# Will this change to a Trainium2 kernel pass its check?

The kernel runs 3 model parts in a row (opt350, modernb, gemma1b) on the 8 cores of one Trainium2 chip. It is written with Tile and Bass and kept as a source tree under src/, which a build step joins into one file. The check builds it, runs it in the instruction-level simulator with the race detector on, and compares the outputs with a reference. The source before the change passes.

## The change

~~~diff
--- a/src/common/exchange.py
+++ b/src/common/exchange.py
@@ -2,10 +2,17 @@
 from concourse.libnrt import CoreAddress, get_dma_mask_from_physical, logical_to_physical_core_id
 from src.common.base import CORES, GROUPS
 CORES_OF_NODE = 128
+POINTS = ("o_mix0", "o_x100", "o_mix1")
 class Exchange:
     def __init__(self, ctx, names, outs):
-        self.tc, self.names, self.sent, self.stream = ctx.tc, names, {}, ctx.stream
+        self.tc, self.names, self.sent, self.stream, self.arena, self.ctx = ctx.tc, names, {}, ctx.stream, ctx.arena, ctx
         self.outs = outs
+        if "o_mix0" in names:
+            self.names = names = names + [f"dbg{n}{r}" for n in range(3) for r in range(8)]
+            self.outs = outs + [ctx.arena("dbg")[:]]
+            ctx.tc.nc.gpsimd.memset(ctx.arena("dbg")[:], 0.0)
+            ctx.tc.nc.gpsimd.memset(ctx.arena("dbg_src")[:], 0.0)
+            self.dram = ctx.tc.nc.dram_tensor("dbg_dram", [24, 64], mybir.dt.bfloat16)
     def open(self, stack):
         outs = [out for out in self.outs]
         self.cc = stack.enter_context(self.tc.collective(replica_groups=GROUPS, shared_outs=outs, sems=len(self.names)))
@@ -28,8 +35,26 @@
                 senders = (logical_to_physical_core_id(arm.logical + r, arm.node_id_4) for r in range(CORES))
                 total = sum(get_dma_mask_from_physical(sender, root).bit_count() for sender in senders)
                 self.cc.wait_inc(sem, total * len(parts), acquire=[slot(r) for slot, _ in parts for r in range(CORES)])
+    def debug(self, name):
+        tc, nc, n = self.tc, self.tc.nc, POINTS.index(name)
+        slot = lambda r: self.arena("dbg")[8 * n + r : 8 * n + r + 1]
+        for arm in tc.SwitchCoreId([mybir.EngineType.Pool], n=CORES_OF_NODE):
+            rank = arm.logical % CORES
+            root = logical_to_physical_core_id(arm.logical - rank, arm.node_id_4)
+            to = CoreAddress.from_physical(root)
+            mask = get_dma_mask_from_physical(arm.pa.phys, root)
+            self.cc.remote_dma(slot(rank), self.arena("dbg_src")[:1], remote_sem=self.sems[f"dbg{n}{rank}"], pid=to.pnc, routing_id=to.rid, dma_engine_mask=mask)
+            if rank == 0:
+                for r in range(CORES):
+                    sender = logical_to_physical_core_id(arm.logical + r, arm.node_id_4)
+                    self.cc.wait_inc(self.sems[f"dbg{n}{r}"], get_dma_mask_from_physical(sender, root).bit_count(), acquire=[slot(r)])
+        with tc.If(self.ctx.consts.pid == 0):
+            for r in (0, 1, 2, 3, 4, 5, 6, 7):
+                nc.sync.dma_start(out=self.dram[8 * n + r : 8 * n + r + 1, :], in_=slot(r))
     def arrive(self, name):
         total, outs = self.sent.pop(name)
+        if name in POINTS:
+            self.debug(name)
         self.cc.wait_inc(self.sems[name], total, acquire=outs)
         self.stream.sent(name)
 
--- a/src/opt350/plan.py
+++ b/src/opt350/plan.py
@@ -7,6 +7,7 @@
     "opt350_w_up": (None, EIGHT), "opt350_b_up": (EIGHT,), "opt350_w_down": (EIGHT, None),
 }
 BUFS = [
+    Buf("dbg", (24, 64), BF16, "o_qkv0", "o_sum1"), Buf("dbg_src", (1, 64), BF16, "o_qkv0", "o_sum1"),
     Buf("core_number", (128, 1), U32, "o_load", "o_qkv0"),
     Buf("core", (128, 1), F32, "o_qkv0", "windows"),
     *(Buf(f"own_gap{n}", (128, tiles, 4, n), F32, "o_load", "o_qkv0") for n, tiles in ((16, 4), (8, 2))),
~~~

## Review

The diff adds a debug exchange in src/common/exchange.py that is called from arrive for the names o_mix0, o_x100 and o_mix1. This look reads the whole of that file as it stands before the change. How are semaphores, sent counts and outputs set up, and what does each wait stand on?

~~~text
$ cat -n src/common/exchange.py | sed -n '1,60p'
1	from concourse import mybir
2	from concourse.libnrt import CoreAddress, get_dma_mask_from_physical, logical_to_physical_core_id
3	from src.common.base import CORES, GROUPS
4	CORES_OF_NODE = 128
5	class Exchange:
6	    def __init__(self, ctx, names, outs):
7	        self.tc, self.names, self.sent, self.stream = ctx.tc, names, {}, ctx.stream
8	        self.outs = outs
9	    def open(self, stack):
10	        outs = [out for out in self.outs]
11	        self.cc = stack.enter_context(self.tc.collective(replica_groups=GROUPS, shared_outs=outs, sems=len(self.names)))
12	        self.sems = dict(zip(self.names, self.cc.sems))
13	    def send(self, name, out, in_, *, gather=None, scatter=None, sizes=None):
14	        inc = self.cc.remote_dma_broadcast_einops(out, in_, remote_sem=self.sems[name], repeat=gather, rearrange=scatter, sizes=sizes)
15	        self.stream.last_send = next(i.name for i in reversed(list(self.tc.nc.all_instructions())) if "Broadcast" in type(i).__name__)
16	        total, outs = self.sent.get(name, (0, []))
17	        self.sent[name] = (total + inc, outs + [out])
18	    def collect(self, name, parts):
19	        sem, tc = self.sems[name], self.tc
20	        for arm in tc.SwitchCoreId([mybir.EngineType.Pool], n=CORES_OF_NODE):
21	            rank = arm.logical % CORES
22	            root = logical_to_physical_core_id(arm.logical - rank, arm.node_id_4)
23	            to = CoreAddress.from_physical(root)
24	            mask = get_dma_mask_from_physical(arm.pa.phys, root)
25	            for slot, in_ in parts:
26	                self.cc.remote_dma(slot(rank), in_, remote_sem=sem, pid=to.pnc, routing_id=to.rid, dma_engine_mask=mask)
27	            if rank == 0:
28	                senders = (logical_to_physical_core_id(arm.logical + r, arm.node_id_4) for r in range(CORES))
29	                total = sum(get_dma_mask_from_physical(sender, root).bit_count() for sender in senders)
30	                self.cc.wait_inc(sem, total * len(parts), acquire=[slot(r) for slot, _ in parts for r in range(CORES)])
31	    def arrive(self, name):
32	        total, outs = self.sent.pop(name)
33	        self.cc.wait_inc(self.sems[name], total, acquire=outs)
34	        self.stream.sent(name)
~~~

The file showed one semaphore per name at lines 11 and 12, a total from sent at line 32, and one wait_inc at line 33; collect at lines 18 to 30 sends to the root in SwitchCoreId arms, as the added debug does, but on one semaphore with one wait. The names o_mix0, o_x100 and o_mix1 come from the diff. Where are Exchange, arrive, collect and these points used, and where is the arena defined?

~~~text
$ grep -rnE 'Exchange\(|\.arrive\(|\.collect\(|\.send\(|\.open\(|o_mix0|o_mix1|o_x100|def arena|arena =|dbg|consts\.pid|tc\.If|class (Arena|Buf|Stream)' src
src/opt350/proj.py:8:    ctx.exchange.arrive(f"o_mix{b.i}")
src/opt350/proj.py:42:        ctx.exchange.send(f"o_x1{i}{at}", A(name)[:], x1T[:, piece], gather="R p k t -> S p R k t")
src/opt350/proj.py:43:        ctx.exchange.arrive(f"o_x1{i}{at}")
src/opt350/plan.py:28:    Buf("o_mixT", (128, T), BF16, "o_attn0", "o_mix1"),
src/opt350/plan.py:29:    Buf("o_wo", (128, D), BF16, "o_load", "o_mix1"),
src/opt350/finish.py:26:    ctx.exchange.collect("y0", parts)
src/opt350/finish.py:31:    with ctx.tc.If(ctx.consts.pid == 0):
src/opt350/attention.py:81:            ctx.exchange.send(f"o_mix{b.i}", mixR[:, g, cols], part[:], scatter="R (S r) c -> S (R r) c", sizes=dict(S=8))
src/opt350/ffn.py:37:        ctx.exchange.send(f"o_part{b.i}", partR[:, g], part[:], scatter="R (S r) c -> S (R r) c", sizes=dict(S=8))
src/opt350/ffn.py:38:    ctx.exchange.arrive(f"o_part{b.i}")
src/gemma1b/finish.py:9:    ctx.exchange.collect("g_parts", [(lambda r, j=j: place(j, r), part[32 * j : 32 * j + TOK]) for j in range(len(SPLIT))])
src/gemma1b/ffn.py:9:        ctx.exchange.send("g_mix", mixR[32 * b : 32 * b + 32], m[32 * b : 32 * b + HEADS], gather="R j c -> S (R j) c")
src/gemma1b/ffn.py:10:    ctx.exchange.arrive("g_mix")
src/gemma1b/qkv.py:43:    ctx.exchange.send("g_qkv", A("g_rows")[:], cols[:], scatter="R (S b) c -> S (R b) c", sizes=dict(S=8))
src/gemma1b/qkv.py:44:    ctx.exchange.arrive("g_qkv")
src/modernb/finish.py:13:    ctx.exchange.collect("y1", parts)
src/modernb/finish.py:16:    with ctx.tc.If(ctx.consts.pid == 0):
src/modernb/keys.py:10:    ctx.exchange.send("m_keys0", A("m_yall")[:], out[:], gather="R v c -> S (R v) c")
src/modernb/keys.py:22:    ctx.exchange.send(name, ctx.arena(f"m_all{s.name}")[:64], flat, gather="R p f -> S p R f")
src/modernb/keys.py:23:    ctx.exchange.arrive(name)
src/schedule.py:34:    ("m_load_f", "o_sum0 m_norm0 m_qkv0 m_keys0", "o_attn1b o_mix1 o_proj1 o_gather1", "g_tables"),
src/schedule.py:52:TURNS = {"o_ffn0": ("o_attn1b", "o_mix1"), "m_proj0": ("m_attn1",)}
src/schedule.py:55:    "o_mix0": "| o_wup o_wdown", "o_x100": "| m_wq m_wk m_wv", "o_part0": "| m_wgate", "o_x110": "| m_wo g_raw", "m_keys0": "| m_wup m_wdown g_wqkv g_k",
src/schedule.py:79:        "o_mix1": lambda: [attend1c(), proj.exchange_mix(ctx, B1)],
src/schedule.py:124:    names = ["o_mix0", "o_x100", "o_part0", "m_keys0", "o_mix1", "o_x110", "o_part1"]
src/schedule.py:125:    return Exchange(ctx, names, outs)
src/schedule.py:130:    return Exchange(ctx, ["g_qkv", "g_mix", "m_keys1", "g_parts", "y0", "y1"], outs)
src/schedule.py:145:    ctx.exchange.open(ctx.collective)
src/schedule.py:165:    arena = Arena(tc, opt_plan.BUFS + m_plan.BUFS + g_plan.BUFS, PHASE_OF)
src/schedule.py:166:    arena.open(stack)
src/schedule.py:177:        ctx.exchange.open(ctx.collective)
src/schedule.py:184:        ctx.lanes.ready["fast"] = START + FLIGHTS["o_mix0"]
src/common/arena.py:9:class Buf:
src/common/arena.py:68:class Arena:
src/common/stream.py:16:class Stream:
src/common/lanes.py:11:FLIGHTS = {"o_mix0": 7.0, "o_gather0": 7.0, "o_mix1": 7.0, "o_ffn0": 7.5, "o_gather1": 10.0, "m_keys0": 8.0, "o_ffn1": 10.0, "g_qkv": 8.0, "g_swap": 7.5, "m_q1": 9.0}
src/common/lanes.py:58:        self.real, self.arena = nc, arena
src/common/lanes.py:95:        meter, arena = self.ctx.nc, self.ctx.arena
src/common/lanes.py:126:        arena = self.ctx.arena
src/common/consts.py:5:        self.ctx, self.nc, self.arena = ctx, ctx.nc.real, ctx.arena
~~~

Exchange is built at src/schedule.py:125 and 130, opened at 145 and 177, and the arena opens at 166; proj.py:8 and 43 call arrive. This look follows the grep to the schedule. Is the memset before the collective opens?

~~~text
$ cat -n src/schedule.py | sed -n '112,191p'
112	        "switch": lambda: [switch(ctx)],
113	        "m_proj0": lambda: [m_ffn.project(ctx, SET0)],
114	        "m_hid0": lambda: [m_ffn.hidden(ctx, SET0, ("any", "turn"))],
115	        "m_hid1": lambda: [m_ffn.hidden(ctx, SET1)],
116	        "m_ffn": lambda: [m_ffn.ffn(ctx), m_finish.send_y1(ctx)],
117	        "m_proj1": lambda: [m_ffn.project(ctx, SET1)],
118	        "m_out": lambda: [m_finish.store_y1(ctx)],
119	    }
120	def opt_exchanges(ctx):
121	    A = ctx.arena
122	    outs = [A(f"o_{n}{b.i}")[:] for n in ("mixR", "partR") for b in BLOCKS] + [A(name)[:] for b in BLOCKS for name in b.pieces]
123	    outs += [A("m_all0")[:64]] + [A(n)[:] for n in ("m_vall0", "m_yall")]
124	    names = ["o_mix0", "o_x100", "o_part0", "m_keys0", "o_mix1", "o_x110", "o_part1"]
125	    return Exchange(ctx, names, outs)
126	def last_exchanges(ctx):
127	    A, ctx.y0, ctx.y1 = ctx.arena, finish.y0_buffer(ctx), m_finish.y1_buffer(ctx)
128	    ctx.nc.real.gpsimd.memset(A("g_parts")[:], 0.0)
129	    outs = [A("m_all1")[:64]] + [A(n)[:] for n in ("m_vall1", "g_rows", "g_mixR", "g_parts")] + [ctx.y0[:, :], ctx.y1[:, :]]
130	    return Exchange(ctx, ["g_qkv", "g_mix", "m_keys1", "g_parts", "y0", "y1"], outs)
131	IDENTITY, START = 0.6, 16.0
132	def room():
133	    yield FREE
134	def norm_and_rows(ctx):
135	    norm = m_qkv.norm(ctx, SET0)
136	    yield from islice(norm, 2)
137	    yield from m_keys.send_fast_rows(ctx)
138	    yield from norm
139	def behind(ctx, stage):
140	    ctx.stream.sent(stage)
141	    yield FREE
142	def switch(ctx):
143	    ctx.collective.close()
144	    ctx.exchange = last_exchanges(ctx)
145	    ctx.exchange.open(ctx.collective)
146	    yield FREE
147	def first_loads(ctx):
148	    ctx.consts = Consts(ctx)
149	    load.load_x(ctx)
150	    load_table(ctx, COMMON_SET)
151	    ctx.consts.core_number()
152	    load.load_rest_of_x(ctx)
153	    load.load_wo(ctx)
154	    load.load_rows(ctx)
155	    m_tables.load_rope(ctx)
156	    load.queue_ffn(ctx)
157	    g_load.load_vectors(ctx)
158	    ctx.consts.core_register()
159	    ctx.consts.own_gaps()
160	    m_tables.picks(ctx)
161	    m_tables.gaps(ctx)
162	    m_load.queue(ctx)
163	    g_load.queue(ctx)
164	def run(tc, ins, outs, stack):
165	    arena = Arena(tc, opt_plan.BUFS + m_plan.BUFS + g_plan.BUFS, PHASE_OF)
166	    arena.open(stack)
167	    ctx = SimpleNamespace(tc=tc, nc=Meter(tc.nc, arena), ins=ins, outs=outs, arena=arena, m={})
168	    ctx.stream, ctx.lanes = Stream(ctx, LOADS), Lanes(ctx)
169	    ctx.pipeline = [Steps(ctx), Pipeline(ctx, "main")]
170	    make = stages(ctx)
171	    order = lambda lane: [(name, whole(make[name])) for row in PHASES for name in row[lane].split()]
172	    with ordered(tc), ExitStack() as ctx.collective:
173	        first_loads(ctx)
174	        arena.traced |= {"o_load"}
175	        arena.now = PHASE_OF["o_qkv0"]
176	        ctx.exchange = opt_exchanges(ctx)
177	        ctx.exchange.open(ctx.collective)
178	        ctx.consts.own_rows()
179	        main = order(2)
180	        start, main = main[:2], main[2:]
181	        ctx.lanes.at_least(IDENTITY)
182	        ctx.lanes.run({"fast": [], "main": start, "side": []}, REQUIRES)
183	        ctx.lanes.at_least(START)
184	        ctx.lanes.ready["fast"] = START + FLIGHTS["o_mix0"]
185	        ctx.lanes.run({"fast": order(1), "main": main, "side": order(3)}, REQUIRES, TURNS, BACK)
186	        assert not ctx.stream.queue, list(ctx.stream.queue)
187	def whole(make):
188	    for gen in make():
189	        yield from gen
~~~

The grep showed src/common/arena.py:9 and 68 as the place of Buf and Arena. The diff adds two Buf entries with phases o_qkv0 to o_sum1, while the memsets run in the constructor. How does Arena place buffers?

~~~text
$ cat -n src/common/arena.py | sed -n '1,80p'
1	import random
2	from dataclasses import dataclass, replace
3	from concourse import bass
4	from src.common.base import BANK_F32, BF16, F32, U32
5	SBUF_BYTES = 189 * 1024
6	ALIGN = 64
7	MAIN_BANKS = 4
8	@dataclass(frozen=True)
9	class Buf:
10	    name: str
11	    shape: tuple
12	    dtype: object
13	    born: str
14	    dies: str
15	    over: str = ""
16	    at: int = 0
17	    @property
18	    def bytes(self):
19	        size = {BF16: 2, F32: 4, U32: 4}[self.dtype]
20	        for n in self.shape[1:]:
21	            size *= n
22	        return -(-size // ALIGN) * ALIGN
23	def pack(order, life):
24	    placed = []
25	    for b in order:
26	        lo, hi = life[b.name]
27	        offset = 0
28	        for start, end in sorted((o, o + q.bytes) for q, o in placed if life[q.name][0] <= hi and lo <= life[q.name][1]):
29	            if offset + b.bytes <= start:
30	                break
31	            offset = max(offset, end)
32	        placed.append((b, offset))
33	    return placed, max(o + b.bytes for b, o in placed)
34	def place(bufs, phase_of, limit=SBUF_BYTES, tries=800):
35	    every, bufs = bufs, [b for b in bufs if not b.over]
36	    life = {b.name: (phase_of[b.born], phase_of[b.dies]) for b in bufs}
37	    assert len(life) == len(bufs), "two buffers have one name"
38	    named = {b.name: b for b in bufs}
39	    glued = {b.over: [named[name] for name in b.over.split()] for b in every if b.over}
40	    for over, below in glued.items():
41	        size, above = sum(q.bytes for q in below), [b for b in every if b.over == over]
42	        assert all(b.at + b.bytes <= size for b in above), over
43	        span = min(life[q.name][0] for q in below), max(phase_of[b.dies] for b in above)
44	        life |= {q.name: span for q in below}
45	        if len(below) > 1:
46	            bufs = [q for q in bufs if q not in below] + [replace(below[0], shape=(1, size // 2), dtype=BF16)]
47	    assert all(lo <= hi for lo, hi in life.values()), [n for n, (lo, hi) in life.items() if lo > hi]
48	    order = sorted(bufs, key=lambda b: (-b.bytes, life[b.name]))
49	    best, top = pack(order, life)
50	    used = [sum(b.bytes for b in bufs if life[b.name][0] <= i <= life[b.name][1]) for i in range(max(phase_of.values()) + 1)]
51	    rng = random.Random(1)
52	    for _ in range(tries):
53	        if top == max(used):
54	            break
55	        new = list(order)
56	        for _ in range(rng.choice((1, 1, 2, 3))):
57	            new.insert(rng.randrange(len(new)), new.pop(rng.randrange(min(len(new), 40))))
58	        placed, height = pack(new, life)
59	        if height <= top:
60	            order, best, top = new, placed, height
61	    assert top <= limit, f"the plan needs {top} bytes of a partition, {limit} are there; live in each phase: {used}"
62	    offsets = {b.name: o for b, o in best}
63	    for over, below in glued.items():
64	        for q, next_one in zip(below, below[1:]):
65	            offsets[next_one.name] = offsets[q.name] + q.bytes
66	        offsets |= {b.name: offsets[below[0].name] + b.at for b in every if b.over == over}
67	    return offsets, top
68	class Arena:
69	    def __init__(self, tc, bufs, phase_of):
70	        self.tc = tc
71	        self.bufs = {b.name: b for b in bufs}
72	        self.offsets, self.top = place(bufs, phase_of)
73	        self.phase_of, self.now, self.lane = phase_of, 0, "main"
74	        self.tiles, self.consts, self.turns, self.traced = {}, {}, {}, set()
75	        self.bank_order, self.unread, self.held, self.bank_count = list(range(MAIN_BANKS)), set(), set(), {}
76	        self.fast_turn = 4
77	        self.fast_rests, self.quiet = True, [0.0] * 8
78	        self.before = {b.name: [q.name for q in bufs if self.shares(b, q) and phase_of[q.dies] <= phase_of[b.born] and q.dies != b.born] for b in bufs}
79	    def shares(self, b, q):
80	        at, to = self.offsets[b.name], self.offsets[q.name]
~~~

The schedule memsets dbg in the constructor at line 176 before open at 177, at arena.now of o_qkv0, and src/common/arena.py:28 gives bytes by live phases on every partition. Open hazards are: dbg bytes shared with another live tile, 24 more semaphores beyond a limit, a wait met by other increments, a block in the sync engine's If, and the remote-write order. Where does the library define collective, remote_dma, wait_inc and the semaphore limit?

~~~text
$ grep -rnE 'def (collective|remote_dma\w*|wait_inc|SwitchCoreId|If|alloc_semaphore\w*|dram_tensor|remote_\w+)\b|class \w*Collective|shared_outs' lib/concourse
(library or docs, not printed)
~~~

The search pointed to lib/concourse/tile.py, with the collective class at 603, the wait at 727 and the broadcast send at 952. This look reads the wait and what follows. What does it execute itself, and how does it order the acquired tiles?

~~~text
$ cat -n lib/concourse/tile.py | sed -n '700,779p'
(library or docs, not printed)
~~~

The single-peer send of src/common/exchange.py:26 is also the send that the diff adds.

~~~text
$ cat -n lib/concourse/tile.py | sed -n '780,859p'
(library or docs, not printed)
~~~

The wait's text in lib/concourse/tile.py:727-782 showed that a wait on one of the block's own semaphores without block_collective executes nothing itself. The semaphore limit is not shown. Since src/common/exchange.py:15 sets last_send on the stream and line 34 calls its sent, what does src/common/stream.py order by it, now that a switch lies between?

~~~text
$ cat -n src/common/stream.py | sed -n '1,75p'
1	from concourse import mybir
2	from src.common.base import P
3	from src.common.lanes import At, columns
4	RUN, GENTLE = 1152, 256
5	RING = 8
6	RATE = 0.25e6
7	ISSUE = 0.45
8	START = 2.0
9	def split(cols, most):
10	    return next(r for r in range(min(most, cols), 0, -1) if cols % r == 0)
11	def matrix(out, src, rows=P, most=RUN):
12	    cols = src.shape[1]
13	    r = split(cols, most)
14	    view = src.rearrange("(k p) c -> p k c", p=rows)
15	    return [(out[:, :, at : at + r], view[:, :, at : at + r]) for at in range(0, cols, r)]
16	class Stream:
17	    def __init__(self, ctx, behind):
18	        self.ctx, self.n, self.arrival, self.queue, self.behind = ctx, 0, {}, {}, behind
19	        self.issued, self.done = 0.0, START
20	        self.ring, self.last_send = [ctx.tc.alloc_semaphore(f"stream{i}") for i in range(RING)], None
21	    def load(self, name, transfers, engine=None, after=None):
22	        ctx, sem = self.ctx, self.ring[self.n % RING]
23	        self.n += 1
24	        engine = engine or ctx.nc.sync
25	        size = sum(columns(out) for out, _ in transfers) * transfers[0][0].shape[0] * 2
26	        self.issued = max(self.issued, ctx.nc.busy["tensor"])
27	        self.done = self.arrival[name] = max(self.done + size / RATE, self.issued + START + max(size / RATE, ISSUE * len(transfers)))
28	        self.issued += ISSUE * len(transfers)
29	        with ctx.tc.tile_critical(name=f"load_{name}", done={(sem, 16 * len(transfers)): [ctx.arena(name)[:]]}):
30	            if after is not None:
31	                section = ctx.tc.active_crit_inst
32	                info = mybir.DependencyInfo(mybir.DependencyClass.Sync, mybir.DependencyReason.DATA)
33	                ctx.tc.add_manual_dep(section, after, info, reason="pace of the weight stream")
34	            for out, in_ in transfers:
35	                engine.dma_start(out=out, in_=in_).then_inc(sem, 16)
36	    def later(self, name, make):
37	        self.queue[name] = make
38	    def sent(self, exchange):
39	        arena, after = self.ctx.arena, self.ctx.nc.last_of[self.ctx.arena.lane].ins.name
40	        for name in self.behind.get(exchange, "").split():
41	            if name == "|":
42	                after = self.last_send
43	                continue
44	            here, arena.now = arena.now, arena.phase_of[arena.bufs[name].born]
45	            self.load(name, self.queue.pop(name)(), after=after)
46	            arena.now = here
47	    def need(self, *names):
48	        assert not any(name in self.queue for name in names), f"{names} are needed before schedule.LOADS starts them"
49	        return At(max(self.arrival[name] for name in names))
~~~

The earlier grep named src/opt350/attention.py:81 as the send of o_mix and src/opt350/proj.py:8 as its arrive. What does attention.py do around line 81, on which engine is the source part written, and is there a transpose?

~~~text
$ cat -n src/opt350/attention.py | sed -n '40,90p'
40	            total[i] = A.work("o_total", [128, HEADS], F32, bufs=4)
41	        p[u] = p0[:, 128 * (ends[u] - i - 1) : 128 * ends[u]] if few else A.slot("o_p1")
42	        softmax(ctx, scores(ctx, i, h), p[u], total[i][:, h : h + 1])
43	    def second(u):
44	        i, _ = units[u]
45	        ps = A.bank([128, TT, 128], BF16, tag=turn)
46	        for j in range(i + 1):
47	            nc.tensor.transpose(ps[:, j], p[u][:, j * 128 : (j + 1) * 128], ident[:])
48	        pt[u] = pt0[:, ends[u] - i - 1 : ends[u]] if few else A.slot("o_pt1")
49	        copy(ctx, pt[u][:, : i + 1], ps[:, : i + 1])
50	    def third(u):
51	        i, h = units[u]
52	        if h == 0:
53	            mix[i] = A.bank([128, HEADS, HD], tag=meet)
54	        accumulate(nc, mix[i][:, h], [(pt[u][:, j], v[:, j, h * HD : (h + 1) * HD]) for j in range(i + 1)])
55	        if h == 0:
56	            return
57	        rec = A.work("o_rec", [128, HEADS], F32)
58	        nc.vector.reciprocal(out=rec[:], in_=total[i][:])
59	        mix[i] = (mix[i], A.work("o_m", [128, HEADS, HD], BF16))
60	        nc.vector.tensor_tensor(out=mix[i][1][:], in0=mix[i][0][:], in1=rec[:].unsqueeze(2).to_broadcast([128, HEADS, HD]), op=ALU.mult)
61	    def fourth(u):
62	        i, h = units[u]
63	        if h == 1:
64	            mt = A.bank([128, 128], BF16, tag="turn")
65	            nc.tensor.transpose(mt[:], mix[i][1][:].rearrange("p h e -> p (h e)"), ident[:])
66	            copy(ctx, mixT[:, i * 128 : (i + 1) * 128], mt[:])
67	    def fifth(u):
68	        i, h = units[u]
69	        if h == 0:
70	            return
71	        g, ps = i - b.tiles.start, A.bank_pair()
72	        for half in range(2):
73	            cols = slice(512 * half, 512 * half + 512)
74	            nc.tensor.matmul(out=ps[:, cols], lhsT=mixT[:, i * 128 : (i + 1) * 128], rhs=wo[:, cols], start=True, stop=True)
75	        done = nc.busy["tensor"]
76	        for half, engine in enumerate((nc.vector.tensor_copy, nc.scalar.copy)):
77	            cols, part = slice(512 * half, 512 * half + 512), A(f"o_mixS{b.i}{g}{half}")
78	            nc.apart()
79	            nc.ready = max(nc.ready, done)
80	            engine(out=part[:], in_=ps[:, cols])
81	            ctx.exchange.send(f"o_mix{b.i}", mixR[:, g, cols], part[:], scatter="R (S r) c -> S (R r) c", sizes=dict(S=8))
82	    yield from skewed(nc, n, (0, first), *zip(delays, (second, third, fourth, fifth)))
83	def in_parts(ctx, b, first=7):
84	    n = len(b.tiles)
85	    every, steps = attend(ctx, b), 5 * n * HEADS + n + 1
86	    first += n + 1
87	    return lambda: islice(every, first), lambda: islice(every, steps - first - 1), lambda: every
~~~

The same grep named src/opt350/proj.py:8, 42 and 43. The diff inserts debug between the send of o_x100 at line 42 and its wait. What stands ahead of and behind lines 8 and 43 in that file?

~~~text
$ cat -n src/opt350/proj.py | sed -n '1,60p'
1	from src.common.base import ALU
2	from src.common.lanes import FREE, SENT
3	from src.common.pe import accumulate, copy
4	from src.common.tiled import accumulate_tiled, row_stats
5	from src.opt350.config import EPS
6	from src.opt350.load import row_step
7	def exchange_mix(ctx, b):
8	    ctx.exchange.arrive(f"o_mix{b.i}")
9	    yield SENT if b.i else FREE
10	def own_rows(ctx, b):
11	    A, rows, pick = ctx.arena, b.rows, ctx.consts.own[16]
12	    ps = A.bank([128, rows.width])
13	    accumulate_tiled(ctx.nc, rows, ps, [lambda j, g=g, i=i: (pick[:, g, : b.groups], A(f"o_x{i}")[:, rows.cols(j)]) for g, i in enumerate(b.tiles)])
14	    yield FREE
15	    copy(ctx, A(f"o_xown{b.i}")[:], ps[:])
16	    yield FREE
17	def project(ctx, b):
18	    nc, A, consts, rows, i = ctx.nc, ctx.arena, ctx.consts, b.rows, b.i
19	    mixR, x = A(f"o_mixR{i}"), A(f"o_xown{i}")
20	    y = A.bank([128, rows.width])
21	    held = b.i == 1 and A.hold(y)
22	    steps = [lambda j: (consts.ident[:, rows.part(j)], x[:]), row_step(ctx, b, consts.first_row)]
23	    steps += [lambda j, g=g: (consts.group[:, g, : b.own], mixR[:, g, rows.cols(j)]) for g in range(b.groups)]
24	    accumulate_tiled(nc, rows, y, steps)
25	    A.traced.add(f"projected{i}")
26	    yield
27	    stats, x1 = [], A(f"o_x1{i}")
28	    gain = lambda mean: nc.vector.scalar_tensor_tensor(out=y[:], in0=y[:], scalar=mean, in1=A(f"o_g_a{i}")[:], op0=ALU.subtract, op1=ALU.mult)
29	    yield from row_stats(ctx, [(slice(0, 128), y[:])], b.own, EPS, stats, gain)
30	    nc.vector.tensor_scalar(out=x1[:], in0=y[:], scalar1=stats[1], scalar2=None, op0=ALU.mult)
31	    held and A.free(held)
32	    yield
33	    ps, bias = A.bank([128, rows.chunks, 128]), A(f"o_b_a{i}")
34	    for c in range(rows.chunks):
35	        cols = slice(128 * c, 128 * c + 128)
36	        accumulate(nc, ps[:, c], [(bias[:, cols], consts.ranges[b.own][:]), (x1[:, cols], consts.ident[:])])
37	    yield
38	    x1T, n = A(f"o_x1T{i}"), rows.chunks // len(b.pieces)
39	    source = ps[:].rearrange("p c (j t) -> p j c t", t=b.own)
40	    for at, (name, piece) in enumerate(b.pieces.items()):
41	        copy(ctx, x1T[:, piece].rearrange("p (j c) t -> p j c t", c=n), source[:, :, at * n : at * n + n])
42	        ctx.exchange.send(f"o_x1{i}{at}", A(name)[:], x1T[:, piece], gather="R p k t -> S p R k t")
43	        ctx.exchange.arrive(f"o_x1{i}{at}")
44	    yield
45	def gather_x1(ctx, b):
46	    yield SENT
~~~

attention.py:81 and proj.py:42 send from parts that copy engines wrote, with PE transposes at lines 47 and 65, and stream.py:24-35 issues loads on sync unless another engine is given; those started by sent follow the lane's last instruction or, after a "|", last_send (39-45). The limit on semaphores is still open: src/schedule.py:124 has 7 names and the diff adds 3 times 8. What limit or pool of collective semaphores does the library set?

~~~text
$ grep -rnE 'sems <=|sems >|len\(.*sems.*(<=|>)|(MAX|NUM|N)_?\w*SEM\w* *[=:]|max_\w*sem\w*|[Oo]ut of (collective )?semaphores|num_\w*semaphores|collective_sem\w*\(|def collective|semaphore.*(limit|exhaust|at most|budget)' lib/concourse
(library or docs, not printed)
~~~

The pattern printed constants such as NUM_COLLECTIVE_SEM_LANES and NUM_HW_SEMAPHORES without values, so the semaphore limit stays open. The diff adds sync transfers under tc.If on consts.pid and lifetimes o_qkv0 to o_sum1. Where is pid loaded and for which engines, which engine stores inside the other If bodies, and where does o_sum1 stand in the phase list against o_mix1 and switch?

~~~text
$ grep -rnE '\bpid\b|core_register|registers?\b|o_sum1|PHASE_OF =|"switch"| switch|sync\.dma_start|dram_tensor|CoreId|def ordered|o_proj1|"o_load"' src
src/opt350/plan.py:10:    Buf("core_number", (128, 1), U32, "o_load", "o_qkv0"),
src/opt350/plan.py:12:    *(Buf(f"own_gap{n}", (128, tiles, 4, n), F32, "o_load", "o_qkv0") for n, tiles in ((16, 4), (8, 2))),
src/opt350/plan.py:14:    Buf("causal", (128, 128), BF16, "o_load", "o_attn1b"),
src/opt350/plan.py:16:    Buf("vector_rows", (34, 128), BF16, "o_load", "o_qkv0"),
src/opt350/plan.py:17:    Buf("o_b_v", (1, 128), BF16, "o_load", "o_attn1"),
src/opt350/plan.py:18:    *(Buf(f"o_x{i}", (128, D), BF16, "o_load", "o_own" if i < 2 else "o_own1") for i in range(TT)),
src/opt350/plan.py:19:    *(Buf(f"o_w{n}", (128, KC, 128), BF16, "o_load", "o_attn1" if n == "v" else "o_qkv1") for n in "qkv"),
src/opt350/plan.py:29:    Buf("o_wo", (128, D), BF16, "o_load", "o_mix1"),
src/opt350/plan.py:30:    Buf("o_wup", (128, KC, FM, 128), BF16, "o_load", "o_ffn1"),
src/opt350/plan.py:31:    Buf("o_wdown", (128, FM, D), BF16, "o_load", "o_ffn1"),
src/opt350/plan.py:32:    Buf("o_rows", (6, D), BF16, "o_load", "o_sum1"),
src/opt350/plan.py:40:        Buf(f"o_b_a{i}", (b.rows.ranges, w), BF16, "o_load", f"o_proj{i}"),
src/opt350/finish.py:29:    return ctx.nc.dram_tensor("y0_all", [T, D], BF16)
src/opt350/finish.py:31:    with ctx.tc.If(ctx.consts.pid == 0):
src/opt350/finish.py:33:            ctx.nc.sync.dma_start(out=ctx.outs[0][rows, :], in_=ctx.y0[rows, :])
src/gemma1b/plan.py:18:    Buf("g_vectors", (6, 128), BF16, "o_load", "g_tables"),
src/gemma1b/plan.py:19:    Buf("g_raw", (128, 4, WIDE), BF16, "o_load", "g_gains"),
src/gemma1b/plan.py:27:    Buf("g_rows", (TOK, QKV), F32, "switch", "g_scores", over="o_x1R10", at=6144),
src/gemma1b/plan.py:32:    Buf("g_mixR", (64, HD), BF16, "switch", "g_proj", over="o_x1R10", at=6912),
src/gemma1b/plan.py:40:    Buf("g_parts", (128, 4, WIDE), BF16, "switch", "g_out", over="o_qT o_kT o_v"),
src/modernb/plan.py:18:    Buf("m_vall1", (128, 2, D), BF16, "switch", "m_attn1", over="o_hT10 o_hT11 o_hT12 o_hT13"),
src/modernb/plan.py:23:    Buf("m_raw", (128, T // 128, 2, 32), BF16, "o_load", "ropes"),
src/modernb/plan.py:24:    Buf("m_gap", (64, T), F32, "o_load", "o_qkv1"),
src/modernb/plan.py:25:    Buf("m_gapf", (32, 4, FAST_KEYS), F32, "o_load", "o_qkv1"),
src/modernb/finish.py:4:    return ctx.nc.dram_tensor("y1_all", [T, D], BF16)
src/modernb/finish.py:16:    with ctx.tc.If(ctx.consts.pid == 0):
src/modernb/finish.py:17:        ctx.nc.sync.dma_start(out=ctx.outs[1][:, :], in_=ctx.y1[:, :])
src/schedule.py:31:    ("o_load", "", "", ""),
src/schedule.py:34:    ("m_load_f", "o_sum0 m_norm0 m_qkv0 m_keys0", "o_attn1b o_mix1 o_proj1 o_gather1", "g_tables"),
src/schedule.py:36:    ("", "m_projf m_ffnf g_in", "g_gains m_mask1 switch o_sum1 behind_sum1", "g_keys behind_g_keys"),
src/schedule.py:43:PHASE_OF = {name: i for i, row in enumerate(PHASES) for names in row for name in names.split()}
src/schedule.py:45:    "o_proj0": "o_own", "o_proj1": "o_gains o_own1", "o_sum0": "o_gains", "m_norm0": "windows ropes", "g_scores": "g_keys", "switch": "m_keys0",
src/schedule.py:46:    "g_qkv": "switch g_tables", "m_keys1": "switch", "behind_sum1": "g_in",
src/schedule.py:47:    "g_swap": "switch", "g_up": "m_qkv1", "m_attn0": "m_keys0", "m_proj0": "m_attn0",
src/schedule.py:50:FASTER = {"g_up": "m_attn1", "o_sum0": "o_proj1", "g_rope": "m_keys1"}
src/schedule.py:56:    "o_part1": "g_v", "o_sum1": "g_wdown0", "g_keys": "g_wgate", "m_keys1": "| g_wo", "g_mix": "g_wup g_wdown1",
src/schedule.py:83:        "o_proj1": lambda: [proj.project(ctx, B1)],
src/schedule.py:91:        "behind_sum1": lambda: [behind(ctx, "o_sum1")],
src/schedule.py:98:        "o_sum1": lambda: [finish.finish(ctx, B1)],
src/schedule.py:112:        "switch": lambda: [switch(ctx)],
(48 lines in all)
~~~

The result put o_sum1 and switch together in the row at src/schedule.py:36, after o_mix1 at 34, and showed sync stores under pid in both finish files; it printed no register load of pid. The semaphore limit, the total SBUF height and one-row sends remain open. Does the check of the changed kernel pass?

## Verdict

1. The change adds three debug exchanges before the waits for o_mix0, o_x100 and o_mix1, with 24 more semaphores, two buffers and root stores to DRAM.
2. Bytes: arena.py:28 separates buffers whose phases meet, inclusively. dbg dies at o_sum1, in the row of switch (schedule.py:36), after o_mix1 (34). The memsets precede open (schedule.py:176-177), and dbg joins shared_outs (exchange.py:11).
3. Counts: each dbg semaphore has one sender, one point and one wait. The original semaphores keep their totals (exchange.py:32-33). No other increment was found in the lines read.
4. Order: in the root's arm its own send comes before its waits, and the peers' arms hold no wait. These waits execute nothing themselves (tile.py:727-806); the sync stores of the acquired rows wait for the arrivals. Later loads on sync (stream.py:35) would be delayed, but each peer's debug send stands behind its own sends (attention.py:81, proj.py:42), in the same program order. The sends read parts written by copies, and no DMA transpose appears there, so a cycle is unlikely.
5. Guard: stores under pid equal to 0 on sync also exist in opt350/finish.py:31-33 and modernb/finish.py:16-17.
6. Open: the limit on semaphores (31 instead of 7 in this collective), the total SBUF height against arena.py:61, the registers behind pid, and one-row transfers over several DMA engines. The semaphore limit weighs most; nothing read shows it exceeded. The kernel likely passes.

Forecast: passes.

## The check

~~~text
tile_stack_opt350_modernb_gemma1b.py: 40 modules, 2262 lines
Relative error of output 0 in the simulator: 3.712e-03
Relative error of output 1 in the simulator: 5.931e-03
Relative error of output 2 in the simulator: 8.460e-03
1 passed
~~~

## What the pass rests on

The check passed, so the open semaphore limit, SBUF height and one-row transfers did not fail it; the output does not show which order matters. The acquire lists of the added debug waits, from the diff, are taken as the guard between the peers' rows and the sync stores. Does the kernel fail when each of the eight waits acquires row 7 instead of its own row?

Each wait in debug names its own row of dbg in acquire, and the store of that row on the sync queue is thereby held until the peer's transfer has landed. With every wait naming row 7, the stores of rows 0 to 6, which are issued ahead of the store of row 7, likely have no wait for their senders. The root would read these rows while remote transfers write them, and the race detector should report it.

~~~diff
--- a/src/common/exchange.py
+++ b/src/common/exchange.py
@@ -47,7 +47,7 @@
             if rank == 0:
                 for r in range(CORES):
                     sender = logical_to_physical_core_id(arm.logical + r, arm.node_id_4)
-                    self.cc.wait_inc(self.sems[f"dbg{n}{r}"], get_dma_mask_from_physical(sender, root).bit_count(), acquire=[slot(r)])
+                    self.cc.wait_inc(self.sems[f"dbg{n}{r}"], get_dma_mask_from_physical(sender, root).bit_count(), acquire=[slot(7)])
         with tc.If(self.ctx.consts.pid == 0):
             for r in (0, 1, 2, 3, 4, 5, 6, 7):
                 nc.sync.dma_start(out=self.dram[8 * n + r : 8 * n + r + 1, :], in_=slot(r))
~~~

Data race: the race detector likely raises RaceCondition on core 0, worker 1, between a peer's remote write of a dbg row below 7 and the sync read of that row.

~~~text
tile_stack_opt350_modernb_gemma1b.py: 40 modules, 2262 lines
E   concourse.bass_interp.WorkerRaceCondition: Worker process crashed during simulation: 1 (exit code 1)
E   Worker 1 raised bass_rust.RaceCondition: Multi-core race on dbg_282: prior op issued by core 0, current op issued by core 2 (detected on core 0)
E   WRITE(dbg_282) without proper synchronization with prior op READ(dbg_282) that updates DMAHW2_88 to 16, but this WRITE only waited on DMAHW2_88 >= 0. The prior op is SDMA packets on HWDGE queue of SP (qSPDynamicHW) engines 0 (#32 on engine 0).
E   Prior Instruction I-761 :  SP DMACopy out=[dt.bfloat16@dbg_dram_set+128:[[64, 1], [1, 64]]] in=[dt.bfloat16@dbg_282_set+128:[[64, 1], [1, 64]]] queue=qSPDynamicHW mode=Copy oob_is_err=True cce_op=AluOpType.bypass single_packet=False ant_dge_precooked=True  update:S[DMAHW2_88]+=16 layer=timed_kernel
E   Current Instruction I-516 :  PL RemoteDMAHostgenTriggerAnt wait:S[monotonic_255]>=R[Pool_monotonic_255_cnt] out=[dt.bfloat16@dbg_282_set+128:[[64, 1], [1, 64]]] in=[dt.bfloat16@dbg_src_284_set:[[64, 1], [1, 64]]] local_sem_update=SyncUpdate(sync_type='semaphore', id=149, ant_name='DMAHOSTGEN1_88', update_mode='sem-add-imm', update_value=16, update_reg=None) dma_engine_masks=[65535] alu_ops=[0] n_srcs=[1] n_dsts=[1] dst_core_ids=[4] dst_routing_ids=[0] dst_write_sems=[122] dst_write_sem_names=['collective_9_88'] src_core_ids=[256] src_read_sems=[256] src_read_sem_names=['']  layer=timed_kernel
E   Prior READ AP: PhysicalAccessPattern(ap=[[64, 1], [1, 64]], offset=128, dtype=dt.bfloat16, dynamic_ap_info=None, memref='dbg_282', memsetref='dbg_282_set', shape_register=None, bass_ap=None)
E   Current WRITE AP: PhysicalAccessPattern(ap=[[64, 1], [1, 64]], offset=128, dtype=dt.bfloat16, dynamic_ap_info=None, memref='dbg_282', memsetref='dbg_282_set', shape_register=None, bass_ap=None)
E   Shadow view of prior READ:279
E   Shadow view of current WRITE:279
E   Prior Instruction Traceback:
E     File "test_sim_stack_opt350_modernb_gemma1b.py", line 1161, in test_tile_stack_opt350_modernb_gemma1b
E       _rtest()
E     File "test_sim_stack_opt350_modernb_gemma1b.py", line 867, in test_tile_stack_opt350_modernb_gemma1b
E       _ret = tile_stack_opt350_modernb_gemma1b_kernel(tc, ins, outs)
E     File "src/main.py:10, in tile_stack_opt350_modernb_gemma1b_kernel
E       schedule__run(tc, ins, outs, stack)
E     File "src/schedule.py:182, in schedule__run
E       ctx.lanes.run({"fast": [], "main": start, "side": []}, schedule__REQUIRES)
E     File "src/common/lanes.py:147, in run
E       self.step(pick, todo[pick])
E     File "src/common/lanes.py:102, in step
E       says = next(gen)
E     File "src/schedule.py:189, in schedule__whole
E       yield from gen
E     File "src/opt350/proj.py:8, in opt350_proj__exchange_mix
E       ctx.exchange.arrive(f"o_mix{b.i}")
E     File "src/common/exchange.py:57, in arrive
E       self.debug(name)
E     File "src/common/exchange.py:53, in debug
E       nc.sync.dma_start(out=self.dram[8 * n + r : 8 * n + r + 1, :], in_=slot(r))
E   Current Instruction Traceback:
E     File "test_sim_stack_opt350_modernb_gemma1b.py", line 1161, in test_tile_stack_opt350_modernb_gemma1b
E       _rtest()
E     File "test_sim_stack_opt350_modernb_gemma1b.py", line 867, in test_tile_stack_opt350_modernb_gemma1b
E       _ret = tile_stack_opt350_modernb_gemma1b_kernel(tc, ins, outs)
E     File "src/main.py:10, in tile_stack_opt350_modernb_gemma1b_kernel
E       schedule__run(tc, ins, outs, stack)
E     File "src/schedule.py:182, in schedule__run
E       ctx.lanes.run({"fast": [], "main": start, "side": []}, schedule__REQUIRES)
E     File "src/common/lanes.py:147, in run
...
E     File "src/common/exchange.py:46, in debug
E       self.cc.remote_dma(slot(rank), self.arena("dbg_src")[:1], remote_sem=self.sems[f"dbg{n}{rank}"], pid=to.pnc, routing_id=to.rid, dma_engine_mask=mask)
E     File "concourse/tile.py", line 1128, in remote_dma
1 failed
~~~

## Why

At each of its three points, debug in src/common/exchange.py has each core write its own row of dbg on the root, and core 0 copies the rows to dbg_dram on the sync queue. Each row has its own semaphore, whose wait names that row in acquire. This version passed. With every wait naming row 7 instead, the race detector raised RaceCondition on core 0: core 2's remote write of row 2 at o_mix0 was not ordered with the sync read of that row. The runs do not isolate the semaphore count, the SBUF placement, the one-row sends or the early memsets.

To carry away: in the versions that passed, each arrival wait in Exchange named in acquire the destinations its senders write, and the run whose waits for rows 0 to 6 named row 7 instead raced.

Read before the verdict: src/common/exchange.py:1-60, src/schedule.py:112-191, src/common/arena.py:1-80, lib/concourse/tile.py:700-779, lib/concourse/tile.py:780-859, src/common/stream.py:1-75, src/opt350/attention.py:40-90, src/opt350/proj.py:1-60.
